# Will this change to a Trainium2 kernel pass its check?

The kernel runs 3 model parts in a row (beit, dsv2, gptneo) on the 8 cores of one Trainium2 chip. It is written with Tile and Bass and kept as a source tree under src/, which a build step joins into one file. The check builds it, runs it in the instruction-level simulator with the race detector on, and compares the outputs with a reference. The source before the change passes.

## The change

~~~diff
--- a/src/beit/attention.py
+++ b/src/beit/attention.py
@@ -1,37 +1,89 @@
 import concourse.bass as bass
 from concourse import mybir
+from src.beit import config
 from src.common.consts import first_column
-from src.beit import config
 ALU = mybir.AluOpType
 ACT = mybir.ActivationFunctionType
 AX = mybir.AxisListType
+TURNED = (3, 7)
+ON_ACT = (0, 2, 4, 6)
 def load(nc, t, ins):
     bias = ins["beit_pos_bias"]
     for h in range(2):
         row = bias[h:h + 1, 0:config.HANKEL]
         windows = bass.AP(tensor=row.tensor, offset=row.offset, ap=[[1, 128], [1, config.HANKEL]])
         nc.scalar.dma_start(t.hank[:, h, :], windows)
-def run(nc, arena, c, t):
+def scores(nc, arena, c, t, s, n):
+    h, i = n // 4, n % 4
+    own, q = slice(h * 64, h * 64 + 64), slice(i * 128, (i + 1) * 128)
+    lo = 384 - 128 * i
+    nc.tensor.matmul(arena.bank(n % 3), c.flip[:], t.hank[:, h, lo:lo + 512], start=True, stop=False)
+    nc.tensor.matmul(arena.bank(n % 3), t.qT[own, q], t.kT[own, :], start=False, stop=True).then_inc(s.pe, 1)
+def mix(nc, arena, t, s, h):
+    own = slice(h * 64, h * 64 + 64)
+    for r in range(4):
+        mm = nc.tensor.matmul(arena.banks[4 + h][own, :], t.v[:, r, own], t.pt[:, h, r, :], start=r == 0, stop=r == 3)
+    mm.then_inc(s.pe, 1)
+def run(nc, arena, c, t, s, at):
+    pe, act, dve, pool = at
     bv = first_column("beit_b_v")
-    for h in range(2):
+    nc.tensor.wait_ge(s.dve, dve)
+    nc.tensor.wait_ge(s.act, act)
+    scores(nc, arena, c, t, s, 0)
+    scores(nc, arena, c, t, s, 1)
+    of_scores = {0: pe + 1, 1: pe + 2}
+    pe += 2
+    evac = {}
+    for n in range(8):
+        h, i = n // 4, n % 4
+        sb, pn, m = arena.bank(n % 3), t.p[:, n % 3, :], t.small[:, 8 + 4 * n:12 + 4 * n]
+        nc.vector.wait_ge(s.pe, of_scores[n])
+        nc.vector.tensor_reduce(m[:, 0:1], sb, AX.X, ALU.max, negate=True).then_inc(s.dve, 1)
+        nc.scalar.wait_ge(s.dve, dve + 1)
+        nc.scalar.activation(pn, sb, ACT.Exp, bias=m[:, 0:1], scale=1.0, accum_out=m[:, 1:2]).then_inc(s.act, 1)
+        nc.vector.wait_ge(s.act, act + 1)
+        nc.vector.reciprocal(m[:, 2:3], m[:, 1:2]).then_inc(s.dve, 1)
+        nc.vector.wait_ge(s.dve, dve + 2)
+        nc.vector.tensor_scalar(pn, pn, m[:, 2:3], None, ALU.mult).then_inc(s.dve, 1)
+        dve, act = dve + 3, act + 1
+        nc.tensor.wait_ge(s.dve, dve)
+        if n >= 2:
+            nc.tensor.wait_ge(*evac[n - 2])
+        tp = arena.bank16(TURNED[n % 2])
+        for r in range(4):
+            turn = nc.tensor.transpose(tp[:, r * 128:(r + 1) * 128], pn[:, r * 128:(r + 1) * 128], c.eye[:])
+        turn.then_inc(s.pe, 1)
+        pe += 1
+        of_turn = pe
+        if n + 2 < 8:
+            scores(nc, arena, c, t, s, n + 2)
+            pe += 1
+            of_scores[n + 2] = pe
+        if n == 5:
+            nc.tensor.wait_ge(*evac[3])
+            nc.tensor.wait_ge(*evac[2])
+            mix(nc, arena, t, s, 0)
+            pe += 1
+            of_mix = pe
+        dst, src = t.pt[:, h, :, i * 128:(i + 1) * 128], tp[:, 0:512].rearrange("p (r t) -> p r t", r=4)
+        if n in ON_ACT:
+            nc.scalar.wait_ge(s.pe, of_turn)
+            nc.scalar.copy(dst, src).then_inc(s.act, 1)
+            act += 1
+            evac[n] = (s.act, act)
+        else:
+            nc.vector.wait_ge(s.pe, of_turn)
+            nc.vector.tensor_copy(dst, src).then_inc(s.dve, 1)
+            dve += 1
+            evac[n] = (s.dve, dve)
+    nc.tensor.wait_ge(*evac[6])
+    nc.tensor.wait_ge(*evac[7])
+    mix(nc, arena, t, s, 1)
+    pe += 1
+    for h, ready in ((0, of_mix), (1, pe)):
         own = slice(h * 64, h * 64 + 64)
-        for i in range(4):
-            n = h * 4 + i
-            s, pn = arena.bank(n % 2), t.p[:, n % 3, :]
-            m = t.small[:, 8 + 4 * n:12 + 4 * n]
-            lo = 384 - 128 * i
-            nc.tensor.matmul(s, c.flip[:], t.hank[:, h, lo:lo + 512], start=True, stop=False)
-            nc.tensor.matmul(s, t.qT[own, i * 128:(i + 1) * 128], t.kT[own, :], start=False, stop=True)
-            nc.vector.tensor_reduce(m[:, 0:1], s, AX.X, ALU.max, negate=True)
-            nc.scalar.activation(pn, s, ACT.Exp, bias=m[:, 0:1], scale=1.0, accum_out=m[:, 1:2])
-            nc.vector.reciprocal(m[:, 2:3], m[:, 1:2])
-            nc.vector.tensor_scalar(pn, pn, m[:, 2:3], None, ALU.mult)
-            tp = arena.bank16(2 + n % 2)
-            for r in range(4):
-                nc.tensor.transpose(tp[:, r * 128:(r + 1) * 128], pn[:, r * 128:(r + 1) * 128], c.eye[:])
-            nc.vector.tensor_copy(t.pt[:, h, :, i * 128:(i + 1) * 128], tp[:, 0:512].rearrange("p (r t) -> p r t", r=4))
-        for r in range(4):
-            nc.tensor.matmul(arena.banks[4][own, :], t.v[:, r, own], t.pt[:, h, r, :], start=r == 0, stop=r == 3)
-        nc.scalar.activation(t.mixT[own, :], arena.banks[4][own, :], ACT.Identity,
-                             bias=c.cols_a[own, bv:bv + 1], scale=1.0)
+        nc.scalar.wait_ge(s.pe, ready)
+        nc.scalar.activation(t.mixT[own, :], arena.banks[4 + h][own, :], ACT.Identity,
+                             bias=c.cols_a[own, bv:bv + 1], scale=1.0).then_inc(s.act, 1)
+    return pe, act + 2, dve, pool
 
--- /dev/null
+++ b/src/beit/loads.py
@@ -0,0 +1,11 @@
+X, WQ, WK, WV, WO, WUP, WDN = 0, 4, 5, 6, 7, 8, 9
+END = 10
+def tiles(ap):
+    return ap.rearrange("(k p) n -> p k n", p=128)
+def loads(t, ins):
+    x = [(t.x[:, i, :], ins["beit_x"][i * 128:(i + 1) * 128, :]) for i in range(4)]
+    w = (("wq", "w_q"), ("wk", "w_k"), ("wv", "w_v"), ("wo", "w_o"), ("wup", "w_up"), ("wdn", "w_down"))
+    return x + [(getattr(t, a)[:], tiles(ins["beit_" + b][:, :])) for a, b in w]
+def tensors(t):
+    return [t.x, t.wq, t.wk, t.wv, t.wo, t.wup, t.wdn]
+
--- a/src/beit/mlp.py
+++ b/src/beit/mlp.py
@@ -1,9 +1,6 @@
 from concourse import mybir
 from src.common.consts import first_column
 ACT = mybir.ActivationFunctionType
-def load(nc, t, ins):
-    nc.sync.dma_start(t.wup[:], ins["beit_w_up"][:, :].rearrange("(k p) n -> p k n", p=128))
-    nc.sync.dma_start(t.wdn[:], ins["beit_w_down"][:, :].rearrange("(k p) n -> p k n", p=128))
 def up(nc, arena, c, t):
     b = first_column("beit_b_up")
     for m in range(4):
--- a/src/beit/norm_in.py
+++ b/src/beit/norm_in.py
@@ -1,27 +1,40 @@
 from concourse import mybir
+from src.beit.loads import X
 from src.common.consts import first_column
-from src.common.norms import inv_sqrt, row_stats
+from src.common.sems import RING
 ALU = mybir.AluOpType
 ACT = mybir.ActivationFunctionType
-def load(nc, t, ins):
-    for i in range(4):
-        nc.sync.dma_start(t.x[:, i, :], ins["beit_x"][i * 128:(i + 1) * 128, :])
-def run(nc, arena, c, t):
+ON_ACT = (2, 3, 6, 7)
+def run(nc, arena, c, t, s):
     g, b = first_column("beit_g_a"), first_column("beit_b_a")
     for i in range(4):
-        row_stats(nc, t.stats[:, i, :, :], t.aggr[:, i, :], t.x[:, i, :])
-        inv_sqrt(nc, t.small[:, i:i + 1], t.aggr[:, i, 1:2], c.eps6[:])
-        nc.vector.tensor_scalar(t.h[:, i, :], t.x[:, i, :], t.aggr[:, i, 0:1], t.small[:, i:i + 1],
-                                ALU.subtract, ALU.mult)
+        nc.vector.wait_ge(s.ring[(X + i) % RING], 16 * ((X + i) // RING + 1))
+        nc.vector.bn_stats(t.stats[:, i, 0, :], t.x[:, i, 0:512])
+        nc.vector.bn_stats(t.stats[:, i, 1, :], t.x[:, i, 512:1024]).then_inc(s.dve, 1)
+        nc.vector.wait_ge(s.dve, 2 * i + 1)
+        nc.vector.bn_aggr(t.aggr[:, i, :], t.stats[:, i, :, :]).then_inc(s.dve, 1)
+        nc.scalar.wait_ge(s.dve, 2 * i + 2)
+        nc.scalar.activation(t.small[:, i:i + 1], t.aggr[:, i, 1:2], ACT.Ln, bias=c.eps6[:]).then_inc(s.act, 1)
+        nc.scalar.wait_ge(s.act, 2 * i + 1)
+        nc.scalar.activation(t.small[:, i:i + 1], t.small[:, i:i + 1], ACT.Exp, scale=-0.5).then_inc(s.act, 1)
+        centre, sem = (nc.vector, s.dve) if i == 3 else (nc.gpsimd, s.pool)
+        centre.wait_ge(s.act, 2 * i + 2)
+        centre.tensor_scalar(t.h[:, i, :], t.x[:, i, :], t.aggr[:, i, 0:1], t.small[:, i:i + 1],
+                             ALU.subtract, ALU.mult).then_inc(sem, 1)
+        nc.tensor.wait_ge(sem, 9 if i == 3 else i + 1)
         for k in range(8):
             out = arena.bank16(k // 2)[:, (k % 2) * 512 + i * 128:(k % 2) * 512 + (i + 1) * 128]
-            nc.tensor.transpose(out, t.h[:, i, k * 128:(k + 1) * 128], c.eye[:])
+            turn = nc.tensor.transpose(out, t.h[:, i, k * 128:(k + 1) * 128], c.eye[:])
+            if i == 3 and k % 2:
+                turn.then_inc(s.pe, 1)
     for k in range(8):
         src = arena.bank16(k // 2)[:, (k % 2) * 512:(k % 2 + 1) * 512]
-        if k % 2:
-            nc.scalar.activation(t.hT[:, k, :], src, ACT.Identity, bias=c.cols_a[:, b + k:b + k + 1],
-                                 scale=c.cols_a[:, g + k:g + k + 1])
+        gain, bias = c.cols_a[:, g + k:g + k + 1], c.cols_a[:, b + k:b + k + 1]
+        if k in ON_ACT:
+            nc.scalar.wait_ge(s.pe, 1 + k // 2)
+            nc.scalar.activation(t.hT[:, k, :], src, ACT.Identity, bias=bias, scale=gain).then_inc(s.act, 1)
         else:
-            nc.vector.tensor_scalar(t.hT[:, k, :], src, c.cols_a[:, g + k:g + k + 1], c.cols_a[:, b + k:b + k + 1],
-                                    ALU.mult, ALU.add)
+            nc.vector.wait_ge(s.pe, 1 + k // 2)
+            nc.vector.tensor_scalar(t.hT[:, k, :], src, gain, bias, ALU.mult, ALU.add).then_inc(s.dve, 1)
+    return 4, 12, 13, 3
 
--- a/src/beit/out_proj.py
+++ b/src/beit/out_proj.py
@@ -5,7 +5,6 @@
 ALU = mybir.AluOpType
 ACT = mybir.ActivationFunctionType
 def load(nc, t, ins, pid):
-    nc.sync.dma_start(t.wo[:], ins["beit_w_o"][:, :].rearrange("(k p) n -> p k n", p=128))
     nc.scalar.dma_start(t.bob[:], ins["beit_b_o"][:].partition_broadcast(64))
     nc.scalar.dma_start(t.xown[:], ins["beit_x"][bass.ds(pid * 64, 64), :])
 def residual(nc, t, ins):
--- a/src/beit/qkv.py
+++ b/src/beit/qkv.py
@@ -1,21 +1,38 @@
 from concourse import mybir
 from src.beit import config
+from src.beit.loads import WK, WQ, WV
+from src.beit.norm_in import ON_ACT
 from src.common.consts import first_column
+from src.common.sems import RING
 ALU = mybir.AluOpType
 ACT = mybir.ActivationFunctionType
-def load(nc, t, ins):
-    for name, w in (("beit_w_q", t.wq), ("beit_w_k", t.wk), ("beit_w_v", t.wv)):
-        nc.sync.dma_start(w[:], ins[name][:, :].rearrange("(k p) n -> p k n", p=128))
-def run(nc, arena, c, t):
+def values(nc, arena, t, r):
+    for k in range(8):
+        mm = nc.tensor.matmul(arena.bank(6)[:, r * 128:(r + 1) * 128], t.hT[:, k, r * 128:(r + 1) * 128], t.wv[:, k, :],
+                              start=k == 0, stop=k == 7)
+    return mm
+def run(nc, arena, c, t, s, at):
+    pe, act, dve, pool = at
     bq, bk = first_column("beit_b_q"), first_column("beit_b_k")
-    for bank, w in ((4, t.wq), (5, t.wk)):
-        for k in range(8):
-            nc.tensor.matmul(arena.bank(bank), w[:, k, :], t.hT[:, k, :], start=k == 0, stop=k == 7)
+    for n in (WQ, WK):
+        nc.tensor.wait_ge(s.ring[n % RING], 16 * (n // RING + 1))
+    for k in range(8):
+        on_act = sum(j in ON_ACT for j in range(k + 1))
+        nc.tensor.wait_ge(s.act, act - 4 + on_act)
+        nc.tensor.wait_ge(s.dve, dve - 4 + k + 1 - on_act)
+        for bank, w in ((4, t.wq), (5, t.wk)):
+            mm = nc.tensor.matmul(arena.bank(bank), w[:, k, :], t.hT[:, k, :], start=k == 0, stop=k == 7)
+            if k == 7:
+                mm.then_inc(s.pe, 1)
+    nc.vector.wait_ge(s.pe, pe + 1)
+    nc.vector.tensor_scalar(t.qT[:], arena.bank(4), c.cols_a[:, bq:bq + 1], config.SCALE, ALU.add, ALU.mult).then_inc(s.dve, 1)
+    nc.scalar.wait_ge(s.pe, pe + 2)
+    nc.scalar.activation(t.kT[:], arena.bank(5), ACT.Identity, bias=c.cols_a[:, bk:bk + 1], scale=1.0).then_inc(s.act, 1)
+    nc.tensor.wait_ge(s.ring[WV % RING], 16 * (WV // RING + 1))
     for r in range(4):
-        for k in range(8):
-            nc.tensor.matmul(arena.bank(6)[:, r * 128:(r + 1) * 128], t.hT[:, k, r * 128:(r + 1) * 128], t.wv[:, k, :],
-                             start=k == 0, stop=k == 7)
-    nc.vector.tensor_scalar(t.qT[:], arena.bank(4), c.cols_a[:, bq:bq + 1], config.SCALE, ALU.add, ALU.mult)
-    nc.scalar.activation(t.kT[:], arena.bank(5), ACT.Identity, bias=c.cols_a[:, bk:bk + 1], scale=1.0)
-    nc.vector.tensor_copy(t.v[:, :, :], arena.bank(6).rearrange("p (r e) -> p r e", r=4))
+        mm = values(nc, arena, t, r)
+    mm.then_inc(s.pe, 1)
+    nc.scalar.wait_ge(s.pe, pe + 3)
+    nc.scalar.copy(t.v[:, :, :], arena.bank(6).rearrange("p (r e) -> p r e", r=4)).then_inc(s.act, 1)
+    return pe + 3, act + 2, dve + 1, pool
 
--- /dev/null
+++ b/src/common/sems.py
@@ -0,0 +1,10 @@
+RING = 24
+class Sems:
+    def __init__(self, tc):
+        self.pe, self.act, self.dve, self.pool, self.sp = (tc.alloc_semaphore(n) for n in ("pe", "act", "dve", "pool", "sp"))
+        self.ring = [tc.alloc_semaphore(f"ring{i}") for i in range(RING)]
+def settle(done, s, at, tensors):
+    for sem, value in zip((s.pe, s.act, s.dve, s.pool), at):
+        if value:
+            done.setdefault((sem, value), []).extend(x[:] for x in tensors)
+
--- /dev/null
+++ b/src/common/stream.py
@@ -0,0 +1,8 @@
+from src.common.sems import RING
+def issue(nc, s, loads, first, last):
+    for n in range(first, last):
+        dst, src = loads[n]
+        if n >= RING:
+            nc.sync.wait_ge(s.ring[n % RING], 16 * (n // RING))
+        nc.sync.dma_start(dst, src).then_inc(s.ring[n % RING], 16)
+
--- a/src/schedule.py
+++ b/src/schedule.py
@@ -7,7 +7,8 @@
 from src.beit import out_proj as b_out
 from src.beit import plan as b_plan
 from src.beit import qkv as b_qkv
-from src.common import consts
+from src.beit import loads as b_loads
+from src.common import consts, stream
 from src.dsv2 import attention as d_attention
 from src.dsv2 import config as d_config
 from src.dsv2 import experts as d_experts
@@ -27,13 +28,15 @@
 from src.gptneo import weights as g_weights
 from src.common.arena import BF16, Arena, Names
 from src.common.exchange import exchange
+from src.common.sems import Sems, settle
 def run(tc, ins, outs):
     nc = tc.nc
     arena = Arena(nc)
     c = Names(arena, consts.TABLE)
     pid = nc.partition_id()
     consts.build(nc, c)
-    t = beit(tc, nc, arena, c, ins, outs, pid)
+    s = Sems(tc)
+    t = beit(tc, nc, arena, c, s, ins, outs, pid)
     d = dsv2(tc, nc, arena, c, ins, outs, pid, t)
     gptneo(tc, nc, arena, c, ins, outs, d)
 def gptneo(tc, nc, arena, c, ins, outs, d):
@@ -79,18 +82,24 @@
     exchange(tc, rows[:, :].rearrange("(a p) c -> p a c", p=128), d.y1n[:], repeat="R p a c -> S p a (R c)")
     nc.sync.dma_start(outs[1][:, :], rows[:, :])
     return d
-def beit(tc, nc, arena, c, ins, outs, pid):
+def beit(tc, nc, arena, c, s, ins, outs, pid):
     t = Names(arena, b_plan.TABLE)
-    b_norm.load(nc, t, ins)
+    nc.scalar.preload_act_table_set("natural_log_exp_and_others")
+    loads = b_loads.loads(t, ins)
+    with tc.tile_critical(name="beit_loads", done={(s.sp, 1): [x[:] for x in b_loads.tensors(t)]}):
+        stream.issue(nc, s, loads, 0, b_loads.END)
+        nc.sync.nop().then_inc(s.sp, 1)
     consts.load_columns(nc, arena, c, ins, "a", 7)
-    b_qkv.load(nc, t, ins)
     b_attention.load(nc, t, ins)
     b_out.load(nc, t, ins, pid)
-    b_mlp.load(nc, t, ins)
-    b_norm.run(nc, arena, c, t)
-    b_qkv.run(nc, arena, c, t)
+    done = {}
+    with tc.tile_critical(name="beit_in", done=done):
+        at = b_norm.run(nc, arena, c, t, s)
+        at = b_qkv.run(nc, arena, c, t, s, at)
+        at = b_attention.run(nc, arena, c, t, s, at)
+        settle(done, s, at, [t.x, t.h, t.hT, t.stats, t.aggr, t.small, t.wq, t.wk, t.wv, t.qT, t.kT, t.v, t.p, t.pt, t.mixT, t.hank,
+                             c.eye, c.flip, c.cols_a, c.eps6, *arena.banks])
     b_out.residual(nc, t, ins)
-    b_attention.run(nc, arena, c, t)
     exchange(tc, t.mixr[:], t.mixT[:], rearrange="R p (S c) -> S p R c")
     b_out.run(nc, arena, c, t)
     exchange(tc, t.hall[:].rearrange("p r k c -> p r (k c)"), t.hs[:].rearrange("p k c -> p (k c)"), repeat="R p c -> S p R c")
~~~

## Review

The change replaces Tile-ordered BEiT instructions with two hand-synchronised critical sections, beit_loads and beit_in. It allocates tiles through Names and plan tables not yet seen. Which lines of src/schedule.py place the BEiT phase and what follows it, before the change?

~~~text
$ cat -n src/schedule.py | sed -n '28,107p'
28	from src.common.arena import BF16, Arena, Names
29	from src.common.exchange import exchange
30	def run(tc, ins, outs):
31	    nc = tc.nc
32	    arena = Arena(nc)
33	    c = Names(arena, consts.TABLE)
34	    pid = nc.partition_id()
35	    consts.build(nc, c)
36	    t = beit(tc, nc, arena, c, ins, outs, pid)
37	    d = dsv2(tc, nc, arena, c, ins, outs, pid, t)
38	    gptneo(tc, nc, arena, c, ins, outs, d)
39	def gptneo(tc, nc, arena, c, ins, outs, d):
40	    t = Names(arena, g_plan.TABLE)
41	    g_weights.load(nc, t, ins)
42	    g_weights.turn_keys(nc, arena, c, t)
43	    exchange(tc, t.xT[:].rearrange("p (r m) c -> p r m c", m=2), d.y1T[:, :, 368:384], repeat="R p m c -> S p R m c")
44	    g_norm.run(nc, arena, c, t)
45	    g_qkv.run(nc, arena, t)
46	    g_attention.run(nc, arena, c, t)
47	    exchange(tc, t.mixall[:], t.mix[:], repeat="R p c -> S p R c")
48	    g_out.rows(nc, arena, c, t)
49	    g_out.run(nc, arena, t)
50	    exchange(tc, t.oall[:], t.o[:], repeat="R p c -> S p R c")
51	    g_out.finish(nc, t)
52	    nc.sync.dma_start(outs[2][:, :], t.xn[:])
53	def dsv2(tc, nc, arena, c, ins, outs, pid, t):
54	    d = Names(arena, d_plan.TABLE)
55	    d_weights.load_attention(nc, d, ins)
56	    d_weights.load_tables(nc, d, ins, pid)
57	    consts.load_columns(nc, arena, c, ins, "b", 7)
58	    d_weights.fold(nc, c, d)
59	    d_weights.tables(nc, arena, c, d, d_config.SCALE)
60	    exchange(tc, d.hT[:].rearrange("p r k c -> p r (k c)"), t.h0T[:].rearrange("p k c -> p (k c)"), repeat="R p c -> S p R c")
61	    exchange(tc, d.resid[:].rearrange("p r k c -> p r (k c)"), t.y0T[:].rearrange("p d (s k) c -> p (d s) (k c)", k=2), rearrange="R p S c -> S p R c")
62	    d_latents.run(nc, arena, c, d, t.h0T)
63	    exchange(tc, d.lat[:], d.lsrc[:], repeat="R p k c -> S p k R c")
64	    d_query.run(nc, arena, d)
65	    d_lift.run(nc, arena, d)
66	    d_attention.run(nc, arena, c, d)
67	    exchange(tc, d.mixall[:].rearrange("p r k c -> p r (k c)"), d.mix[:].rearrange("p k c -> p (k c)"), repeat="R p c -> S p R c")
68	    d_weights.load_experts(nc, d, ins)
69	    d_out.run(nc, arena, c, d)
70	    exchange(tc, d.ssall[:], d.ssrow[:], repeat="R p c -> S (R p) c")
71	    exchange(tc, d.xall[:].rearrange("p r k c -> p r (k c)"), d.xg[:].rearrange("p k c -> p (k c)"), repeat="R p c -> S p R c")
72	    d_norm.run(nc, arena, c, d)
73	    d_experts.up(nc, arena, d)
74	    d_experts.down(nc, arena, d)
75	    exchange(tc, d.yall[:].rearrange("p r k c -> p r (k c)"), d.ysrc[:].rearrange("p s k c -> p s (k c)"), rearrange="R p S c -> S p R c")
76	    d_finish.run(nc, arena, c, d)
77	    d_finish.natural(nc, arena, c, d)
78	    rows = nc.dram_tensor("y1_rows", [384, 2048], BF16)
79	    exchange(tc, rows[:, :].rearrange("(a p) c -> p a c", p=128), d.y1n[:], repeat="R p a c -> S p a (R c)")
80	    nc.sync.dma_start(outs[1][:, :], rows[:, :])
81	    return d
82	def beit(tc, nc, arena, c, ins, outs, pid):
83	    t = Names(arena, b_plan.TABLE)
84	    b_norm.load(nc, t, ins)
85	    consts.load_columns(nc, arena, c, ins, "a", 7)
86	    b_qkv.load(nc, t, ins)
87	    b_attention.load(nc, t, ins)
88	    b_out.load(nc, t, ins, pid)
89	    b_mlp.load(nc, t, ins)
90	    b_norm.run(nc, arena, c, t)
91	    b_qkv.run(nc, arena, c, t)
92	    b_out.residual(nc, t, ins)
93	    b_attention.run(nc, arena, c, t)
94	    exchange(tc, t.mixr[:], t.mixT[:], rearrange="R p (S c) -> S p R c")
95	    b_out.run(nc, arena, c, t)
96	    exchange(tc, t.hall[:].rearrange("p r k c -> p r (k c)"), t.hs[:].rearrange("p k c -> p (k c)"), repeat="R p c -> S p R c")
97	    b_mlp.up(nc, arena, c, t)
98	    b_mlp.down(nc, arena, t)
99	    exchange(tc, t.yall[:].rearrange("p r k c -> p r (k c)"), t.ysrc[:].rearrange("p s k c -> p s (k c)"), rearrange="R p S c -> S p R c")
100	    b_finish.run(nc, arena, c, t)
101	    b_finish.natural(nc, arena, c, t)
102	    rows = nc.dram_tensor("y0_rows", [512, 1024], BF16)
103	    exchange(tc, rows[:, :], t.y0[:], repeat="R p c -> S (R p) c")
104	    nc.sync.dma_start(outs[0][:, :], rows[:, :])
105	    return t
~~~

schedule.py lines 82 to 105 gave the BEiT order. Which docs pages describe tile_critical and done?

~~~text
$ grep -rnE 'tile_critical|done=|critical section' docs
(library or docs, not printed)
~~~

Names and Arena come from src/common/arena.py by schedule.py line 28. How are bytes and PSUM banks placed there, and does one tensor per bank exist?

~~~text
$ cat -n src/common/arena.py | sed -n '1,60p'
1	from concourse import mybir
2	BF16, F32 = mybir.dt.bfloat16, mybir.dt.float32
3	P = 128
4	BASE, END = 16640, 229344
5	REGIONS = {
6	    "const": (0, 10240),
7	    "gate": (10240, 28160),
8	    "up": (38400, 28160),
9	    "down": (66560, 28672),
10	    "attn": (95232, 29696),
11	    "raw": (124928, 30720),
12	    "early": (155648, 42496),
13	    "act": (198144, 14560),
14	}
15	assert all(a + n <= END - BASE for a, n in REGIONS.values())
16	class Arena:
17	    def __init__(self, nc):
18	        self.nc = nc
19	        slab = nc.alloc_sbuf_tensor("arena", [P, END - BASE - 64], mybir.dt.uint8)
20	        assert slab is not None
21	        self.banks = [nc.alloc_psum_tensor(f"bank{i}", [P, 512], F32) for i in range(8)]
22	    def place(self, name, region, at, shape, dtype=BF16):
23	        first, room = REGIONS[region]
24	        size = (2 if dtype == BF16 else 4)
25	        for n in shape[1:]:
26	            size *= n
27	        assert at % 32 == 0 and at + size <= room, f"{name}: {at} + {size} bytes in {region} of {room}"
28	        return self.nc.alloc_sbuf_tensor_at(name, list(shape), dtype, offset=BASE + first + at)
29	    def bank(self, i, cols=512, rows=P):
30	        return self.banks[i][0:rows, 0:cols]
31	    def bank16(self, i):
32	        return self.banks[i][:, :].bitcast(BF16)
33	class Names:
34	    def __init__(self, arena, table):
35	        for name, (region, at, shape, dtype) in table.items():
36	            setattr(self, name.split(".")[1], arena.place(name, region, at, shape, dtype))
~~~

The BEiT table is b_plan.TABLE, src/beit/plan.py by the import in the diff context. Which offsets and lengths do p, pt, small, hank, h, hT, wq and mixT take, and which overlap?

~~~text
$ cat -n src/beit/plan.py | sed -n '1,70p'
1	from src.common.arena import BF16, F32
2	TABLE = {
3	    "beit.wq": ("early", 0, [128, 8, 128], BF16),
4	    "beit.wk": ("early", 2048, [128, 8, 128], BF16),
5	    "beit.wv": ("early", 4096, [128, 8, 128], BF16),
6	    "beit.wo": ("early", 6144, [128, 8, 1024], BF16),
7	    "beit.wup": ("early", 22528, [128, 8, 512], BF16),
8	    "beit.wdn": ("early", 30720, [128, 4, 1024], BF16),
9	    "beit.hank": ("early", 38912, [128, 2, 896], BF16),
10	    "beit.x": ("down", 0, [128, 4, 1024], BF16),
11	    "beit.h": ("down", 8192, [128, 4, 1024], BF16),
12	    "beit.hT": ("down", 16384, [128, 8, 512], BF16),
13	    "beit.qT": ("down", 24576, [128, 512], BF16),
14	    "beit.kT": ("down", 25600, [128, 512], BF16),
15	    "beit.v": ("down", 26624, [128, 4, 128], BF16),
16	    "beit.mixT": ("down", 27648, [128, 512], BF16),
17	    "beit.pt": ("down", 8192, [128, 2, 4, 512], BF16),
18	    "beit.p": ("act", 0, [128, 3, 512], BF16),
19	    "beit.x1": ("down", 16384, [64, 1024], F32),
20	    "beit.hn": ("down", 20480, [64, 1024], BF16),
21	    "beit.lsa": ("down", 22528, [64, 1024], BF16),
22	    "beit.bob": ("act", 0, [64, 1024], BF16),
23	    "beit.xown": ("act", 8192, [64, 1024], BF16),
24	    "beit.xres": ("act", 3072, [64, 1024], F32),
25	    "beit.mixr": ("act", 7168, [128, 8, 64], BF16),
26	    "beit.hs": ("act", 8192, [128, 8, 64], BF16),
27	    "beit.x1bT": ("act", 9216, [128, 8, 64], F32),
28	    "beit.hall": ("down", 0, [128, 8, 8, 64], BF16),
29	    "beit.ysrc": ("down", 8192, [128, 8, 8, 64], BF16),
30	    "beit.yall": ("down", 16384, [128, 8, 8, 64], BF16),
31	    "beit.hid": ("down", 24576, [128, 4, 512], BF16),
32	    "beit.y0T": ("act", 11264, [128, 2, 8, 64], BF16),
33	    "beit.h0T": ("act", 8192, [128, 8, 64], BF16),
34	    "beit.y0": ("act", 0, [64, 1024], BF16),
35	    "beit.sq": ("act", 2048, [128, 512], BF16),
36	    "beit.rinv": ("act", 13312, [128, 64], F32),
37	    "beit.stats": ("act", 13568, [128, 4, 2, 6], F32),
38	    "beit.aggr": ("act", 13760, [128, 4, 2], F32),
39	    "beit.small": ("act", 13824, [128, 64], F32),
40	    "beit.bls": ("act", 14080, [128, 8], F32),
41	}
~~~

plan.py puts beit.bob at act 0 (64 partitions, 1024 BF16, 2048 bytes) and beit.p at act 0 (3 times 512 BF16, 3072 bytes), so they share bytes, and the change traces residual after attention. Possible hazards are bob overwritten by p, pt over h, count slips, ring depth and DVE/PE order. What reads bob in out_proj.py, and when?

~~~text
$ cat -n src/beit/out_proj.py | sed -n '1,60p'
1	import concourse.bass as bass
2	from concourse import mybir
3	from src.common.consts import first_column
4	from src.common.norms import inv_sqrt, row_stats
5	ALU = mybir.AluOpType
6	ACT = mybir.ActivationFunctionType
7	def load(nc, t, ins, pid):
8	    nc.sync.dma_start(t.wo[:], ins["beit_w_o"][:, :].rearrange("(k p) n -> p k n", p=128))
9	    nc.scalar.dma_start(t.bob[:], ins["beit_b_o"][:].partition_broadcast(64))
10	    nc.scalar.dma_start(t.xown[:], ins["beit_x"][bass.ds(pid * 64, 64), :])
11	def residual(nc, t, ins):
12	    nc.scalar.dma_start(t.lsa[:], ins["beit_ls_a"][:].partition_broadcast(64))
13	    nc.gpsimd.tensor_tensor(t.xres[:], t.bob[:], t.lsa[:], ALU.mult)
14	    nc.gpsimd.tensor_tensor(t.xres[:], t.xres[:], t.xown[:], ALU.add)
15	def run(nc, arena, c, t):
16	    g, b = first_column("beit_g_m"), first_column("beit_b_m")
17	    bd, ls = first_column("beit_b_down"), first_column("beit_ls_m")
18	    for n in range(2):
19	        out = arena.bank(5 + n, rows=64)
20	        for k in range(8):
21	            nc.tensor.matmul(out, t.mixr[:, k, :], t.wo[:, k, n * 512:(n + 1) * 512], start=k == 0, stop=k == 7)
22	        cols = slice(n * 512, (n + 1) * 512)
23	        nc.vector.tensor_tensor(t.x1[:, cols], out, t.lsa[:, cols], ALU.mult)
24	        nc.vector.tensor_tensor(t.x1[:, cols], t.x1[:, cols], t.xres[:, cols], ALU.add)
25	    row_stats(nc, t.stats[0:64, 0, :, :], t.aggr[0:64, 0, :], t.x1[:])
26	    inv_sqrt(nc, t.small[0:64, 0:1], t.aggr[0:64, 0, 1:2], c.eps6[0:64, :])
27	    nc.vector.tensor_scalar(t.hn[:], t.x1[:], t.aggr[0:64, 0, 0:1], t.small[0:64, 0:1], ALU.subtract, ALU.mult)
28	    tp = arena.bank16(7)
29	    for k in range(8):
30	        nc.tensor.transpose(tp[:, k * 64:(k + 1) * 64], t.hn[:, k * 128:(k + 1) * 128], c.eye[0:64, 0:64])
31	    for k in range(8):
32	        nc.vector.tensor_scalar(t.hs[:, k, :], tp[:, k * 64:(k + 1) * 64], c.cols_a[:, g + k:g + k + 1],
33	                                c.cols_a[:, b + k:b + k + 1], ALU.mult, ALU.add)
34	    nc.vector.tensor_tensor(t.bls[:], c.cols_a[:, bd:bd + 8], c.cols_a[:, ls:ls + 8], ALU.mult)
35	    xt = arena.bank(0)
36	    for k in range(8):
37	        nc.tensor.transpose(xt[:, k * 64:(k + 1) * 64], t.x1[:, k * 128:(k + 1) * 128], c.eye32[0:64, 0:64])
38	    for k in range(8):
39	        nc.scalar.activation(t.x1bT[:, k, :], xt[:, k * 64:(k + 1) * 64], ACT.Identity, bias=t.bls[:, k:k + 1], scale=1.0)
~~~

Lines 12 to 14 of out_proj.py show GpSimd reading bob in residual, traced after beit_in, where p has been written on the same bytes; bob should fire as an overwrite unless something refuses it. The docs grep names programming-models/02-tile.md lines 118 to 160 for critical sections and done. What orders a section against earlier and later instructions on overlapping memory?

~~~text
$ cat -n docs/trainium-docs/programming-models/02-tile.md | sed -n '114,168p'
(library or docs, not printed)
~~~

Where a section has done=, 02-tile.md makes it the kernel's task that the body itself waits out each DMA counted on an unlisted semaphore; done= of beit_loads lists sp alone, so wo, wup and wdn are a possible hazard too. The diff waits for ring semaphores of X, WQ, WK and WV, and no ring wait for WO, WUP or WDN stands in it. Where in src are wo, wup and wdn read, and by which engine?

~~~text
$ grep -rnE 't\.(wo|wup|wdn)\b' src
src/gptneo/weights.py:2:    for w, key in ((t.wq, "gptneo_w_q"), (t.wk, "gptneo_w_k"), (t.wv, "gptneo_w_v"), (t.wo, "gptneo_w_o")):
src/gptneo/out_proj.py:6:        nc.tensor.matmul(out, t.mixall[:, k // 2, (k % 2) * 16:(k % 2) * 16 + 16], t.wo[:, k, :], start=k == 0, stop=k == 15)
src/beit/mlp.py:5:    nc.sync.dma_start(t.wup[:], ins["beit_w_up"][:, :].rearrange("(k p) n -> p k n", p=128))
src/beit/mlp.py:6:    nc.sync.dma_start(t.wdn[:], ins["beit_w_down"][:, :].rearrange("(k p) n -> p k n", p=128))
src/beit/mlp.py:11:            nc.tensor.matmul(arena.bank(1 + m), t.wup[:, k, m * 128:(m + 1) * 128], t.hall[:, :, k, :],
src/beit/mlp.py:19:            nc.tensor.matmul(out, t.wdn[:, k, f * 128:(f + 1) * 128], t.hid[:, k, :], start=k == 0, stop=k == 3)
src/beit/plan.py:6:    "beit.wo": ("early", 6144, [128, 8, 1024], BF16),
src/beit/plan.py:7:    "beit.wup": ("early", 22528, [128, 8, 512], BF16),
src/beit/plan.py:8:    "beit.wdn": ("early", 30720, [128, 4, 1024], BF16),
src/beit/out_proj.py:8:    nc.sync.dma_start(t.wo[:], ins["beit_w_o"][:, :].rearrange("(k p) n -> p k n", p=128))
src/beit/out_proj.py:21:            nc.tensor.matmul(out, t.mixr[:, k, :], t.wo[:, k, n * 512:(n + 1) * 512], start=k == 0, stop=k == 7)
src/dsv2/weights.py:9:    nc.sync.dma_start(t.wo[:], ins["dsv2_w_o"][:, :].rearrange("(k p) n -> p k n", p=128))
src/dsv2/out_proj.py:11:            nc.tensor.matmul(out, t.wo[:, kt, m * 128:(m + 1) * 128], t.mixall[:, kt // 2, kt % 2, :],
~~~

out_proj.py line 21 and mlp.py lines 11 and 19 read wo, wup and wdn on PE, and no ring wait for them appears in the diff. Which library lines detect reads of another tensor's bytes?

~~~text
$ grep -rnE 'class .*(Race|Uninit|Stale|Overwrit|Clobber|BankConflict|Unwritten)|enable_race|race_detect|uninit' lib/concourse
(library or docs, not printed)
~~~

The grep showed check_uninitialized_reads at line 176 of lib/concourse/timeline_sim.py. Which lines of lib/concourse describe what that check counts as an unwritten or foreign read?

~~~text
$ grep -rnE 'check_uninitialized_reads|[Uu]ninitialized read|another tensor|belongs to' lib/concourse
(library or docs, not printed)
~~~

The grep pointed to lib/concourse/bass_interp_rust.pyi lines 453 to 465, where reading another tensor's bytes is mentioned. What exactly raises there?

~~~text
$ cat -n lib/concourse/bass_interp_rust.pyi | sed -n '436,482p'
(library or docs, not printed)
~~~

bass_interp_rust.pyi lines 461 to 463 describe check_uninitialized_reads, by default True, as whether a read has to find bytes whose last write went through the tensor it reads; the comment gives unwritten bytes and another tensor's bytes as the cases that raise. Also open is whether any file in src waits on a semaphore outside the shown diff. Which lines of src hold wait_ge, then_inc, drain or all_engine_barrier today?

~~~text
$ grep -rnE 'wait_ge|then_inc|drain|barrier|add_manual_dep|synchronizes' src
(nothing)
~~~

No src line matched wait_ge, then_inc, drain, barrier, add_manual_dep or synchronizes. Still open are bob under p, and wo, wup and wdn without a ring wait. Which of the two does the check report first, if either?

## Verdict

1. The change puts input norm, QKV and attention into beit_in, ordered by own counts, and loads weights in beit_loads. out_proj.residual, formerly traced before attention.run, now follows the section.
2. Bytes: plan.py lines 18 and 22 place p (3 x 512 BF16, 3072 bytes) and bob (1024 BF16, 2048 bytes, 64 partitions) both at act 0. The load of bob stays ahead of the section. The section's Exp activations and DVE scalings write p over it. Then GpSimd reads bob (out_proj.py line 13). By 02-tile.md, at the edges of a section with done=, Tile orders accesses to tensors that alloc_sbuf_tensor_at placed on shared bytes under different names, so this is an ordered read of p's bytes. Formerly it preceded p. check_uninitialized_reads, by default True, asks that a read find bytes whose last write went through the tensor it reads (bass_interp_rust.pyi lines 461 to 463), and bob's read would not. This is likely to fire.
3. wo, wup and wdn: sp is incremented by a nop that waits for no DMA, and ring 7, 8, 9 have no wait in the diff or src. PE reads wo at out_proj.py line 21: a possible data race, left open. It comes after the mixT exchange, so it is likely later than bob's read, which needs lsa.
4. Counts: pe 4+3+18=25, act 12+2+14=28, dve 13+1+28=42, pool 3 match the increments. The score banks, turned banks 3 and 7, pt over h, and each evac wait are ordered by the diff's lines; no cycle was found.
5. Heaviest: bob under p, a bad read.

Forecast: bad read.

## The check

~~~text
tile_stack_beit_dsv2_gptneo.py: 36 modules, 984 lines
E   concourse.bass_interp.WorkerFailure: Worker process crashed during simulation: 2 (exit code 1), 3 (exit code 1), 6 (exit code 1)
E   Worker 2 raised RuntimeError: Attempt to read data for sbuf tensor timed_kernel/beit.bob_143 (id: 38) accessed memory that's potentially conflicting with
E     - timed_kernel/beit.p_139 (debug: Some(OpDebugInfo(OpDebugInfoData { op_name: None, tensorizer_id: None, filename: Some("tile_stack_beit_dsv2_gptneo.py"), lineno: Some(31), bass_funcname: Some("common_arena__Arena.place"), kernel_name: Some("test_tile_stack_beit_dsv2_gptneo:timed_kernel"), 
E    [len(self.mem_ids) = 125]
E   caused by RuntimeError: in instruction I-529: OpDebugInfo(OpDebugInfoData { op_name: None, tensorizer_id: None, filename: Some("tile_stack_beit_dsv2_gptneo.py"), lineno: Some(330), bass_funcname: Some("beit_out_proj__residual"), kernel_name: Some("test_tile_stack_beit_dsv2_gptneo:timed_kernel"), 
E   (The other workers' errors are in this exception's `raised`, and on stderr.)
1 failed
~~~

## Finding the cause

The check answered that the bob read fires: the read of beit.bob in residual meets bytes last written through beit.p. Whether the wo, wup and wdn loads race was not shown, since the run ended there. Do the log's lines for workers 3 and 6 name anything else?

~~~text
$ grep -rnE 'RaceCondition|SemaphoreRace|Attempt to read|Worker [0-9]|tile_critical|[Ww]arning' check.log
16:Worker 6 failed:
33:RuntimeError: Attempt to read data for sbuf tensor timed_kernel/beit.bob_143 (id: 38) accessed memory that's potentially conflicting with
36:Worker 3 failed:
53:RuntimeError: Attempt to read data for sbuf tensor timed_kernel/beit.bob_143 (id: 38) accessed memory that's potentially conflicting with
56:Worker 2 failed:
73:RuntimeError: Attempt to read data for sbuf tensor timed_kernel/beit.bob_143 (id: 38) accessed memory that's potentially conflicting with
90:E   Worker 2 raised RuntimeError: Attempt to read data for sbuf tensor timed_kernel/beit.bob_143 (id: 38) accessed memory that's potentially conflicting with
~~~

A new place for bob in act needs bytes that are free there until residual has run; plan.py line 32 puts y0T at act 11264. Which lines write or read y0T, x1bT and rinv, and when?

~~~text
$ grep -rnE 'y0T|x1bT|t\.rinv|h0T' src/beit
src/beit/plan.py:27:    "beit.x1bT": ("act", 9216, [128, 8, 64], F32),
src/beit/plan.py:32:    "beit.y0T": ("act", 11264, [128, 2, 8, 64], BF16),
src/beit/plan.py:33:    "beit.h0T": ("act", 8192, [128, 8, 64], BF16),
src/beit/plan.py:36:    "beit.rinv": ("act", 13312, [128, 64], F32),
src/beit/finish.py:11:        nc.vector.scalar_tensor_tensor(t.y0T[:, 0, k, :], y[:, k * 64:(k + 1) * 64], c.cols_a[:, ls + k:ls + k + 1],
src/beit/finish.py:12:                                       t.x1bT[:, k, :], ALU.mult, ALU.add)
src/beit/finish.py:13:    nc.vector.tensor_tensor(t.sq[:], t.y0T[:, 0, :, :].rearrange("p k t -> p (k t)"),
src/beit/finish.py:14:                            t.y0T[:, 0, :, :].rearrange("p k t -> p (k t)"), ALU.mult)
src/beit/finish.py:15:    nc.gpsimd.tensor_copy(t.y0T[:, 1, :, :], t.y0T[:, 0, :, :])
src/beit/finish.py:19:    inv_sqrt(nc, t.rinv[:], ss, c.eps6[:], 1.0 / 1024)
src/beit/finish.py:20:    nc.vector.tensor_tensor(t.h0T[:, :, :], t.y0T[:, 0, :, :], t.rinv[:, :].unsqueeze(1).broadcast_to([128, 8, 64]), ALU.mult)
src/beit/finish.py:24:        nc.tensor.transpose(tp[0:64, k * 128:(k + 1) * 128], t.y0T[:, 0, k, :], c.eye[:])
src/beit/out_proj.py:38:        nc.scalar.activation(t.x1bT[:, k, :], xt[:, k * 64:(k + 1) * 64], ACT.Identity, bias=t.bls[:, k:k + 1], scale=1.0)
~~~

Tiles of other phases could also lie in act at 11264 before residual runs. Which plan lines place tiles in act?

~~~text
$ grep -rnE '"act",' src
src/common/sems.py:4:        self.pe, self.act, self.dve, self.pool, self.sp = (tc.alloc_semaphore(n) for n in ("pe", "act", "dve", "pool", "sp"))
src/beit/plan.py:18:    "beit.p": ("act", 0, [128, 3, 512], BF16),
src/beit/plan.py:22:    "beit.bob": ("act", 0, [64, 1024], BF16),
src/beit/plan.py:23:    "beit.xown": ("act", 8192, [64, 1024], BF16),
src/beit/plan.py:24:    "beit.xres": ("act", 3072, [64, 1024], F32),
src/beit/plan.py:25:    "beit.mixr": ("act", 7168, [128, 8, 64], BF16),
src/beit/plan.py:26:    "beit.hs": ("act", 8192, [128, 8, 64], BF16),
src/beit/plan.py:27:    "beit.x1bT": ("act", 9216, [128, 8, 64], F32),
src/beit/plan.py:32:    "beit.y0T": ("act", 11264, [128, 2, 8, 64], BF16),
src/beit/plan.py:33:    "beit.h0T": ("act", 8192, [128, 8, 64], BF16),
src/beit/plan.py:34:    "beit.y0": ("act", 0, [64, 1024], BF16),
src/beit/plan.py:35:    "beit.sq": ("act", 2048, [128, 512], BF16),
src/beit/plan.py:36:    "beit.rinv": ("act", 13312, [128, 64], F32),
src/beit/plan.py:37:    "beit.stats": ("act", 13568, [128, 4, 2, 6], F32),
src/beit/plan.py:38:    "beit.aggr": ("act", 13760, [128, 4, 2], F32),
src/beit/plan.py:39:    "beit.small": ("act", 13824, [128, 64], F32),
src/beit/plan.py:40:    "beit.bls": ("act", 14080, [128, 8], F32),
src/dsv2/plan.py:35:    "dsv2.v": ("act", 3072, [128, 3, 256], BF16),
src/dsv2/plan.py:36:    "dsv2.p": ("act", 4608, [128, 3, 384], BF16),
src/dsv2/plan.py:37:    "dsv2.mix": ("act", 6912, [128, 2, 384], BF16),
src/dsv2/plan.py:38:    "dsv2.xg": ("act", 9216, [128, 2, 384], BF16),
src/dsv2/plan.py:39:    "dsv2.sq": ("act", 13312, [128, 384], BF16),
src/dsv2/plan.py:40:    "dsv2.rst": ("act", 0, [128, 384], F32),
src/dsv2/plan.py:41:    "dsv2.ssrow": ("act", 1536, [1, 384], F32),
src/dsv2/plan.py:42:    "dsv2.sil": ("act", 3072, [128, 2, 384], BF16),
src/dsv2/plan.py:43:    "dsv2.prod": ("act", 4608, [128, 2, 384], BF16),
src/dsv2/plan.py:44:    "dsv2.y1T": ("act", 6912, [128, 2, 384], BF16),
src/dsv2/plan.py:45:    "dsv2.y1n": ("act", 9216, [128, 3, 256], BF16),
~~~

Which lines of the changed src name WO, WUP, WDN or a ring wait?

~~~text
$ grep -rnE '\b(WO|WUP|WDN)\b|s\.ring|s\.sp' src
src/schedule.py:89:    with tc.tile_critical(name="beit_loads", done={(s.sp, 1): [x[:] for x in b_loads.tensors(t)]}):
src/schedule.py:91:        nc.sync.nop().then_inc(s.sp, 1)
src/common/stream.py:6:            nc.sync.wait_ge(s.ring[n % RING], 16 * (n // RING))
src/common/stream.py:7:        nc.sync.dma_start(dst, src).then_inc(s.ring[n % RING], 16)
src/beit/norm_in.py:11:        nc.vector.wait_ge(s.ring[(X + i) % RING], 16 * ((X + i) // RING + 1))
src/beit/loads.py:1:X, WQ, WK, WV, WO, WUP, WDN = 0, 4, 5, 6, 7, 8, 9
src/beit/qkv.py:18:        nc.tensor.wait_ge(s.ring[n % RING], 16 * (n // RING + 1))
src/beit/qkv.py:31:    nc.tensor.wait_ge(s.ring[WV % RING], 16 * (WV // RING + 1))
~~~

The log named a read of beit.bob for workers 2, 3 and 6, and the grep matched no race report. The grep showed act 11264 shared just with y0T among BEiT tiles, which finish.py line 11 writes later, and sp raised by a nop with no ring wait for wo, wup and wdn. Does the kernel pass once bob lies apart from p?

The message names a read of beit.bob that found bytes last written through beit.p, in residual of src/beit/out_proj.py. plan.py lines 18 and 22 place both at act 0: p spans bytes 0 to 3072, bob 0 to 2048 on 64 partitions. The scalar DMA of out_proj.load fills bob, then beit_in runs attention, whose Exp writes p over it, and then GpSimd reads bob in residual. Before the change, schedule.py traced residual ahead of attention.run, so bob was spent when p arrived. The line that set it off is the attention.run call moved into beit_in, ahead of residual. Residual as it stands cannot go ahead of the section, because lsa (down 22528 to 24576), which out_proj.run reads later, shares bytes with hT (16384 to 24576). So bob is given bytes of its own until residual.

~~~diff
--- a/src/beit/plan.py
+++ b/src/beit/plan.py
@@ -19,7 +19,7 @@
     "beit.x1": ("down", 16384, [64, 1024], F32),
     "beit.hn": ("down", 20480, [64, 1024], BF16),
     "beit.lsa": ("down", 22528, [64, 1024], BF16),
-    "beit.bob": ("act", 0, [64, 1024], BF16),
+    "beit.bob": ("act", 11264, [64, 1024], BF16),
     "beit.xown": ("act", 8192, [64, 1024], BF16),
     "beit.xres": ("act", 3072, [64, 1024], F32),
     "beit.mixr": ("act", 7168, [128, 8, 64], BF16),
~~~

The report on beit.bob should be gone, since bytes 11264 to 13312 of act hold no other tile until y0T is written in finish. Whether the kernel passes is less sure: the reads of wo, wup and wdn on PE have no ring wait, and a race report on wo is the likely next result.

~~~text
tile_stack_beit_dsv2_gptneo.py: 36 modules, 984 lines
Relative error of output 0 in the simulator: 3.508e-03
Relative error of output 1 in the simulator: 6.215e-03
Relative error of output 2 in the simulator: 6.606e-03
1 passed
~~~

## Why

In src/beit/plan.py, beit.bob and beit.p both stood at act 0. The change to src/schedule.py traced attention inside the section beit_in, ahead of residual, while out_proj.load still filled bob before the section. Attention therefore wrote p over bob before GpSimd read bob in residual. Workers 2, 3 and 6 raised on a read of beit.bob, and the printed message of worker 2 names beit.p and residual. With bob moved to act 11264 and nothing else altered in the changed source, the check passed.

In the versions shown, bob's read held where it was traced before p's writes or where bob lay apart from p, and failed where p was written on shared bytes between bob's load and its read.

Read before the verdict: src/schedule.py:28-107, src/common/arena.py:1-60, src/beit/plan.py:1-70, src/beit/out_proj.py:1-60, docs/trainium-docs/programming-models/02-tile.md:114-168, lib/concourse/bass_interp_rust.pyi:436-482.
